# Will this change to a Trainium2 kernel pass its check?

The kernel runs 3 model parts in a row (pe, gru, lumina) on the 8 cores of one Trainium2 chip. It is written with Tile and Bass and kept as a source tree under src/, which a build step joins into one file. The check builds it, runs it in the instruction-level simulator with the race detector on, and compares the outputs with a reference. The source before the change passes.

## The change

~~~diff
--- a/src/common/norm.py
+++ b/src/common/norm.py
@@ -50,8 +50,8 @@
             last = affine(k, line, out[:, i], c[:, i], gain(i), bias(i))
         marks.append((line, last))
     return marks
-def short_norm(k, x_mark, x, xb, ready, c, sq, ln, rstd, chunks, n, width, eps, banks, out, gain, bias, follow):
-    nc, sb, half = k.nc, k.sb, chunks // 2
+def short_norm(k, x_mark, x, xb, ready, c, sq, ln, rstd, chunks, n, width, eps, banks, out, gain, bias, parts, follow):
+    nc, sb = k.nc, k.sb
     wide = lambda column: column.unsqueeze(2).broadcast_to([P, column.shape[1], n])
     row = lambda ap, count=chunks: ap.unsqueeze(1).broadcast_to([P, count, n])
     total = sums(k, [(xb[:, i], *ready) for i in range(chunks)], banks[0], n)
@@ -68,7 +68,7 @@
     yield
     k.dve.after(k.dve, gained)
     k.dve.after(k.act, m)
-    for i, part in enumerate((slice(0, half), slice(half, chunks))):
-        k.dve.chain(nc.vector.tensor_mul(c[:, part], c[:, part], row(rstd, half)))
+    for i, part in enumerate(parts):
+        k.dve.chain(nc.vector.tensor_mul(c[:, part], c[:, part], row(rstd, part.stop - part.start)))
         follow(i, k.dve.mark(nc.vector.tensor_add(out[:, part], c[:, part], wide(bias[:, part]))))
 
--- a/src/lumina/attention.py
+++ b/src/lumina/attention.py
@@ -15,10 +15,11 @@
         maxima[h] = k.dve.mark(nc.vector.reduce_max(out=sb.l_m2[:, 2 * h : 2 * h + 2], in_=ps.rearrange("p (t n) -> p t n", t=TILES), axis=AXIS.X))
     ring = softmax.Pass(BANKS_ROW)
     for h in range(HEADS):
-        rows[h] = softmax.max_rows(k, sb.l_m2[:, 2 * h : 2 * h + 2], maxima[h], TILES, ring, sb.l_qa[64:65, h], k.act)
+        copier = (k.act, k.act, k.dve)[h]
+        rows[h] = copier, softmax.max_rows(k, sb.l_m2[:, 2 * h : 2 * h + 2], maxima[h], TILES, ring, sb.l_qa[64:65, h], copier)
     for h in range(HEADS):
         ps = sb.bank(BANKS_SCORE[h])
-        k.pe.after(k.act, rows[h])
+        k.pe.after(*rows[h])
         for t in range(TILES):
             inst = nc.tensor.matmul(ps[:, t * TOKENS : (t + 1) * TOKENS], lhsT=sb.l_ka[:, h, t * P : (t + 1) * P], rhs=sb.l_qa[:, h], start=True, stop=True)
         k.act.after(k.pe, k.pe.mark(inst))
--- a/src/lumina/config.py
+++ b/src/lumina/config.py
@@ -8,5 +8,6 @@
 EPS = 1e-6
 SCALE = 0.125
 GRU_WIDTH = 768
+PARTS = (slice(0, 8), slice(8, 12))
 SHIFT_A, GAIN_A, GATE_A, SHIFT_M, GAIN_M, GATE_M = range(6)
 
--- a/src/lumina/enter.py
+++ b/src/lumina/enter.py
@@ -17,7 +17,7 @@
     k.dve.after(k.dve, x)
     idle()
     mean = row(sb.bank(BANKS_NORM[0])[:, 0:n])
-    centred = k.dve.mark(nc.vector.scalar_tensor_tensor(out=sb.l_cx[:, :, :], in0=mean, scalar=-1.0 / GRU_WIDTH, in1=sb.l_xT[:, :, :], op0=ALU.mult, op1=ALU.add))
+    centred = k.dve.mark(nc.vector.scalar_tensor_tensor(out=sb.l_cx[:, :, :], in0=mean, scalar=-1.0 / GRU_WIDTH, in1=sb.l_xT[:, 0:XC], op0=ALU.mult, op1=ALU.add))
     k.act.after(k.dve, centred)
     squared = k.act.mark(nc.scalar.activation(out=sb.l_sqx[:, :, :], in_=sb.l_cx[:, :, :], func=ACT.Square))
     total = norm.sums(k, [(sb.l_sqx[:, c], k.act, squared) for c in range(XC)], BANKS_NORM[1], n)
@@ -26,6 +26,9 @@
     k.dve.after(k.dve, centred)
     normed = k.dve.mark(nc.vector.tensor_mul(sb.l_nT[:, :, :], sb.l_cx[:, :, :], row(sb.l_rx[:, 0])))
     k.pool.after(k.dve, normed)
+    k.pool.after(k.pool, k.pool.n)
+    k.pool.after(k.dve, x)
+    k.pool.mark(nc.gpsimd.tensor_copy(sb.l_xT[:, XC:], sb.l_xT[:, 0:XC]))
     k.x.gather("nall", sb.l_nall[:, :, :, :].rearrange("p r c t -> p r (c t)"), sb.l_nT[:, :, :].rearrange("p c t -> p (c t)"), (k.pool, "mod"))
     return x, ((k.act, root), (k.dve, normed))
 def load_angles(k):
--- a/src/lumina/mlp.py
+++ b/src/lumina/mlp.py
@@ -2,7 +2,7 @@
 from src.common.names import ACT, P
 from src.common.warm import warm
 from src.lumina import reduce
-from src.lumina.config import GATE_M, HC, KC, TOKENS
+from src.lumina.config import GATE_M, HC, KC, PARTS, TOKENS
 BANKS_GATE, BANKS_UP, BANKS_DOWN, BANKS_SUM, BANKS_ROWS = (banks.of(n) for n in ("gate", "gated", "part2", "sum2", "rows2"))
 def hidden(k):
     nc, sb = k.nc, k.sb
@@ -13,7 +13,7 @@
         gate, up = sb.bank(BANKS_GATE[j % 2])[:, 0:TOKENS], sb.bank(BANKS_UP[j % 2])[:, 0:TOKENS]
         k.pe.after(k.act, silu.get(j - 2))
         for c in range(KC):
-            k.x.arrived(k.pe, ("h2a", "h2b")[c // 6])
+            k.x.arrived(k.pe, "h2a" if c < PARTS[0].stop else "h2b")
             inst = nc.tensor.matmul(gate, lhsT=sb.l_w_gate[:, c, j * P : (j + 1) * P], rhs=sb.l_h2all[:, :, c], start=(c == 0), stop=(c == KC - 1))
         k.act.after(k.pe, k.pe.mark(inst))
         k.act.after(k.dve, hid.get(j - 2))
@@ -39,22 +39,20 @@
             k.pe.after(k.dve, hid[j])
             inst = nc.tensor.matmul(ps, lhsT=sb.l_w_down[:, j, m * P : (m + 1) * P], rhs=sb.l_hid[:, j], start=(j == 0), stop=(j == HC - 1))
         spreads.append(reduce.spread(k, m, ps, k.pe.mark(inst)))
-        if m % reduce.HALF == reduce.HALF - 1:
-            reduce.send(k, "ff", spreads, "h2b")
+        reduce.send(k, "ff", spreads, "h2b")
     k.dve.after(k.dve, x2_mark)
     k.pe.after(*spreads[8])
     warm(k, BANKS_DOWN[0], 4)
-    for half in range(2):
-        chunks = slice(reduce.HALF * half, reduce.HALF * (half + 1))
+    for half, chunks in enumerate(PARTS):
         reduce.gated(k, "ff", half, BANKS_SUM[half], GATE_M, sb.l_c2[:, chunks])
         y = k.dve.mark(nc.vector.tensor_add(sb.l_y[:, chunks], sb.l_c2[:, chunks], sb.l_x2[:, chunks]))
         warm(k, BANKS_DOWN[0], 2)
         ps = sb.bank_bf(BANKS_ROWS[half])[0:32]
         k.pe.after(k.dve, y)
-        for c in range(reduce.HALF):
-            inst = nc.tensor.transpose(ps[:, c * P : (c + 1) * P], sb.l_y[:, reduce.HALF * half + c], sb.k_ident[:, :])
+        for c in range(reduce.count(half)):
+            inst = nc.tensor.transpose(ps[:, c * P : (c + 1) * P], sb.l_y[:, chunks.start + c], sb.k_ident[:, :])
         line, copy = ((k.act, nc.scalar.copy), (k.dve, nc.vector.tensor_copy))[half]
         line.after(k.pe, k.pe.mark(inst))
-        cols = slice(reduce.HALF * P * half, reduce.HALF * P * (half + 1))
-        follow(half, sb.l_yn[:, cols], (line, line.mark(copy(sb.l_yn[:, cols], ps[:, 0 : reduce.HALF * P]))))
+        cols = slice(P * chunks.start, P * chunks.stop)
+        follow(half, sb.l_yn[:, cols], (line, line.mark(copy(sb.l_yn[:, cols], ps[:, 0 : reduce.count(half) * P]))))
 
--- a/src/lumina/output.py
+++ b/src/lumina/output.py
@@ -2,42 +2,44 @@
 from src.common.names import P
 from src.common.warm import warm
 from src.lumina import mod, reduce
-from src.lumina.config import EPS, GATE_A, KC, OWN, SHIFT_M, TOKENS, WIDTH
+from src.lumina.config import EPS, GATE_A, KC, OWN, PARTS, SHIFT_M, TOKENS, WIDTH
 BANKS, BANKS_SUM, BANKS_NORM, BANK_SPARE = (banks.of(n) for n in ("part", "sum", "l_norm", "warm_wo2"))
 def partials(k, mixed):
     nc, sb = k.nc, k.sb
-    spreads = []
-    for h in range(3):
-        k.pe.after(k.dve, mixed[h])
+    spreads, banks_of = [], lambda m: sb.bank(BANKS[m % 4])[:, 0:TOKENS]
     for i in range(2):
         k.stream.wait(k.pe, f"l_w_o{i}")
+    def product(m, chunk):
+        if m >= 4 and chunk == 0:
+            k.pe.after(*spreads[m - 4])
+        for h in ((0, 1), (2,))[chunk]:
+            k.pe.after(k.dve, mixed[h])
+        w = sb.l_w_o[:, chunk, m * P : (m + 1) * P]
+        return nc.tensor.matmul(banks_of(m), lhsT=w, rhs=sb.l_mix[:, chunk], start=chunk == 0, stop=chunk == 1)
+    for m in range(4):
+        product(m, 0)
     for m in range(KC):
-        ps = sb.bank(BANKS[m % 4])[:, 0:TOKENS]
-        cols = slice(m * P, (m + 1) * P)
         if m >= 4:
-            k.pe.after(*spreads[m - 4])
-        nc.tensor.matmul(ps, lhsT=sb.l_w_o[:, 0, cols], rhs=sb.l_mix[:, 0], start=True, stop=False)
-        mark = k.pe.mark(nc.tensor.matmul(ps, lhsT=sb.l_w_o[:, 1, cols], rhs=sb.l_mix[:, 1], start=False, stop=True))
-        spreads.append(reduce.spread(k, m, ps, mark))
-        if m % reduce.HALF == reduce.HALF - 1:
-            reduce.send(k, "att", spreads, "nall")
+            product(m, 0)
+        mark = k.pe.mark(product(m, 1))
+        spreads.append(reduce.spread(k, m, banks_of(m), mark))
+        reduce.send(k, "att", spreads, "nall")
 def finish(k, x_mark, idle):
     nc, sb = k.nc, k.sb
     idle()
     k.dve.after(k.dve, x_mark)
-    for half in range(2):
-        chunks = slice(reduce.HALF * half, reduce.HALF * (half + 1))
+    for part, chunks in enumerate(PARTS):
         x2 = sb.l_x2[:, chunks]
-        reduce.gated(k, "att", half, BANKS_SUM[half], GATE_A, x2)
-        k.dve.mark(nc.vector.tensor_add(sb.l_x2b[:, chunks], x2, sb.l_xT[:, :, :]))
-        x2_mark = k.dve.mark(nc.vector.tensor_add(x2, x2, sb.l_xT[:, :, :]))
-    def gather(half, mark):
-        chunks = slice(6 * half, 6 * half + 6)
+        reduce.gated(k, "att", part, BANKS_SUM[part], GATE_A, x2)
+        k.dve.mark(nc.vector.tensor_add(sb.l_x2b[:, chunks], x2, sb.l_xT[:, chunks]))
+        x2_mark = k.dve.mark(nc.vector.tensor_add(x2, x2, sb.l_xT[:, chunks]))
+    def gather(part, mark):
+        chunks = PARTS[part]
         k.pool.after(k.dve, mark)
-        k.x.gather(f"h2{'ab'[half]}", sb.l_h2all[:, :, chunks].rearrange("p r c t -> p r (c t)"), sb.l_h2[:, chunks].rearrange("p c t -> p (c t)"), (k.pool, "att1"))
+        k.x.gather(f"h2{'ab'[part]}", sb.l_h2all[:, :, chunks].rearrange("p r c t -> p r (c t)"), sb.l_h2[:, chunks].rearrange("p c t -> p (c t)"), (k.pool, "att1"))
     steps = norm.short_norm(
         k, x2_mark, sb.l_x2[:, :, :], sb.l_x2b[:, :, :], (k.dve, x2_mark - 1), sb.l_c[:, :, :], sb.l_sq2[:, :, :], sb.l_rstd[:, 1], sb.l_rstd[:, 0], KC, OWN, WIDTH,
-        consts.eps(k, EPS), BANKS_NORM, sb.l_h2[:, :, :], sb.l_g2[:, :], mod.vector(k, SHIFT_M, 0, KC), gather,
+        consts.eps(k, EPS), BANKS_NORM, sb.l_h2[:, :, :], sb.l_g2[:, :], mod.vector(k, SHIFT_M, 0, KC), PARTS, gather,
     )
     for count in (4, 8):
         next(steps)
--- a/src/lumina/plan.py
+++ b/src/lumina/plan.py
@@ -30,7 +30,7 @@
     ("l_f3", L0 + 15360, (P, 576), F32, "gru", "l_in"),
     ("l_f4", L0 + 52480, (P, 576), F32, "gru", "l_in"),
     ("l_f5", W0 + 19968, (P, 576), F32, "gru", "l_in"),
-    ("l_xT", L1, (P, 6, 32), BF, "l_in", "l_wo"),
+    ("l_xT", L1, (P, 12, 32), BF, "l_in", "l_wo"),
     ("l_angx", W0 + 84480, (P, 8, 2, 32, 2), BF, "gru", "l_in"),
     ("l_angn", L0 + 7424, (P, 2, 2, 32), BF, "up", "l_in"),
     ("l_cosT", W0 + 86784, (P, 256), BF, "gru", "l_qkv"),
--- a/src/lumina/reduce.py
+++ b/src/lumina/reduce.py
@@ -1,7 +1,8 @@
 from src.common.names import P
 from src.lumina import mod
-from src.lumina.config import KC, OWN
-HALF = KC // 2
+from src.lumina.config import OWN, PARTS
+def count(part):
+    return PARTS[part].stop - PARTS[part].start
 def spread(k, m, ps, mark):
     dst, src = k.sb.l_send[:, :, m], ps.rearrange("p (s t) -> p s t", t=OWN)
     line, copy = ((k.act, k.nc.scalar.copy), (k.dve, k.nc.vector.tensor_copy))[m % 2]
@@ -9,22 +10,22 @@
     k.x.departed(line, k.send_free)
     return line, line.mark(copy(dst, src))
 def send(k, key, spreads, behind):
-    half = len(spreads) // HALF - 1
-    chunks = slice(HALF * half, HALF * (half + 1))
-    for line, mark in spreads[-2:]:
-        k.pool.after(line, mark)
-    dst = k.sb.l_recv[:, :, :].rearrange("p r (m t) -> p r m t", t=OWN)[:, :, chunks].rearrange("p r m t -> p r (m t)")
-    k.x.scatter(f"{key}{half}", dst, k.sb.l_send[:, :, chunks].rearrange("p s m t -> p s (m t)"), (k.pool, behind))
-def total(k, key, half, bank):
-    cols = slice(HALF * OWN * half, HALF * OWN * (half + 1))
-    ps = k.sb.bank(bank)[:, 0 : HALF * OWN]
-    k.x.arrived(k.pe, f"{key}{half}")
+    for i, chunks in enumerate(PARTS):
+        if len(spreads) == chunks.stop:
+            for line, mark in spreads[-2:]:
+                k.pool.after(line, mark)
+            dst = k.sb.l_recv[:, :, :].rearrange("p r (m t) -> p r m t", t=OWN)[:, :, chunks].rearrange("p r m t -> p r (m t)")
+            k.x.scatter(f"{key}{i}", dst, k.sb.l_send[:, :, chunks].rearrange("p s m t -> p s (m t)"), (k.pool, behind))
+def total(k, key, part, bank):
+    cols, n = slice(PARTS[part].start * OWN, PARTS[part].stop * OWN), count(part) * OWN
+    ps = k.sb.bank(bank)[:, 0:n]
+    k.x.arrived(k.pe, f"{key}{part}")
     for r in range(8):
         inst = k.nc.tensor.matmul(ps, lhsT=k.sb.k_ident[:, :], rhs=k.sb.l_recv[:, r, cols], start=(r == 0), stop=(r == 7))
     return ps.rearrange("p (m t) -> p m t", t=OWN), k.pe.mark(inst)
-def gated(k, key, half, bank, which, out):
-    sums, mark = total(k, key, half, bank)
-    gate = mod.vector(k, which, HALF * half, HALF).unsqueeze(2).broadcast_to([P, HALF, OWN])
+def gated(k, key, part, bank, which, out):
+    sums, mark = total(k, key, part, bank)
+    gate = mod.vector(k, which, PARTS[part].start, count(part)).unsqueeze(2).broadcast_to([P, count(part), OWN])
     k.dve.after(k.pe, mark)
     return k.dve.chain(k.nc.vector.tensor_mul(out, sums, gate))
 
--- a/src/pe/output.py
+++ b/src/pe/output.py
@@ -69,7 +69,7 @@
     next(first)
     last = norm.short_norm(
         k, last_mark, sb.pe_x2e[:, :, B], sb.pe_x2b[:, :, B], rounded, sb.pe_cb[:, :, :], sb.pe_sq[:, :, B], sb.pe_rstd[:, 1, B], sb.pe_rstd[:, 0, B], KC, OWN - P,
-        WIDTH, eps, BANKS_NORM_B, sb.pe_h2[:, :, B], vectors.col(k, "pe_g_m", 0, KC), vectors.col(k, "pe_b_m", 0, KC), lambda i, m: ready.append((k.dve, m)),
+        WIDTH, eps, BANKS_NORM_B, sb.pe_h2[:, :, B], vectors.col(k, "pe_g_m", 0, KC), vectors.col(k, "pe_b_m", 0, KC), (slice(0, KC),), lambda i, m: ready.append((k.dve, m)),
     )
     next(last)
     next(first)
--- a/src/schedule.py
+++ b/src/schedule.py
@@ -16,7 +16,7 @@
 def stages(k):
     sb = k.sb
     y0, y1 = Rows(k, "y0", 160, 1024), Rows(k, "y1", 96, 768)
-    y2 = [Rows(k, f"y2{half}", 32, 768) for half in "ab"]
+    y2 = [Rows(k, "y2a", 32, 1024), Rows(k, "y2b", 32, 512)]
     with passage(k, "trunk", plan.trunk_use(sb.rows), (), (y0, y1)):
         y, entry, angles = pe.run(k)
         angles.spread(k)
@@ -25,7 +25,7 @@
         x, free = enter.norm_and_send(k, g, late, lambda: y0_rows.turn(range(4)))
         folded.scale()
         folded.weights()
-        last = rows_of(k, sb.l_xT[:, :, :], (k.dve, x), banks.of("rows1_late"), sb.g_y1[:, 1], k.act)
+        last = rows_of(k, sb.l_xT[:, 0:6], (k.dve, x), banks.of("rows1_late"), sb.g_y1[:, 1], k.act)
         y0_rows.turn(range(4, 8))
         wide, narrow = y0_rows.copy()
         for line, mark in free:
@@ -58,11 +58,11 @@
     y0.store(k, k.outs[0], 10)
     y1.store(k, k.outs[1], 6)
     with passage(k, "tail", plan.TAIL_USE, y2[:1], y2[1:]):
-        mlp_of_lumina.run(k, x2, lambda half, rows, ready: y2[half].send(k, 0, 32, rows, ready))
+        mlp_of_lumina.run(k, x2, lambda part, rows, ready: y2[part].send(k, 0, 32, rows, ready))
         k.x.departed(k.pool, k.x.sent)
         y2[0].arrived(k, k.sp)
-    y2[0].store(k, k.outs[2], 2, slice(0, 768))
+    y2[0].store(k, k.outs[2], 2, slice(0, 1024))
     with passage(k, "last", (), y2[1:]):
         y2[1].arrived(k, k.sp)
-    y2[1].store(k, k.outs[2], 2, slice(768, 1536), (k.nc.sync, k.nc.scalar))
+    y2[1].store(k, k.outs[2], 2, slice(1024, 1536), (k.nc.sync, k.nc.scalar))
 
~~~

## Review

The change widens l_xT from 6 to 12 chunks and splits the lumina exchange into parts of 8 and 4 chunks. Which lines of src/ name l_xT or L1?

~~~text
$ grep -rnE 'l_xT|\bL1\b|\bL0 =|\bW0 =' src
src/gru/plan.py:3:W0 = 4096
src/schedule.py:28:        last = rows_of(k, sb.l_xT[:, :, :], (k.dve, x), banks.of("rows1_late"), sb.g_y1[:, 1], k.act)
src/lumina/output.py:32:        k.dve.mark(nc.vector.tensor_add(sb.l_x2b[:, chunks], x2, sb.l_xT[:, :, :]))
src/lumina/output.py:33:        x2_mark = k.dve.mark(nc.vector.tensor_add(x2, x2, sb.l_xT[:, :, :]))
src/lumina/plan.py:3:W0 = 68608
src/lumina/plan.py:5:L0, L1 = A0, A0 + 29184 + 18048
src/lumina/plan.py:33:    ("l_xT", L1, (P, 6, 32), BF, "l_in", "l_wo"),
src/lumina/plan.py:71:MIDDLE_USE = ("k_mats", "k_eps", "g_yT", "g_y1", "l_mod", "l_g2", "l_recv", "l_x2", "l_xT", "l_x2b", "l_c", "l_sq2", "l_rstd", "l_h2", "l_h2all")
src/lumina/enter.py:13:        x = k.dve.mark(nc.vector.tensor_copy(sb.l_xT[:, chunks], late.banks[i]))
src/lumina/enter.py:14:        parts += [(sb.l_xT[:, c], k.dve, x) for c in range(3 * i, 3 * i + 3)]
src/lumina/enter.py:20:    centred = k.dve.mark(nc.vector.scalar_tensor_tensor(out=sb.l_cx[:, :, :], in0=mean, scalar=-1.0 / GRU_WIDTH, in1=sb.l_xT[:, :, :], op0=ALU.mult, op1=ALU.add))
~~~

The grep listed every line naming l_xT: plan.py 33 and 71, enter.py 13, 14 and 20, output.py 32 and 33, schedule.py 28; L1 is A0 + 29184 + 18048. Widening doubles its bytes from 384 to 768 per partition. What else lies from L1 to L1 + 768 during the phases l_in to l_wo in src/lumina/plan.py?

~~~text
$ cat -n src/lumina/plan.py | sed -n '1,80p'
1	from src.common.names import BF, F32, P
2	from src.pe.plan import A0, W_DN
3	W0 = 68608
4	V0 = 4096
5	L0, L1 = A0, A0 + 29184 + 18048
6	ROWS = (
7	    ("l_w_qkv", W0, (P, 12, 576), BF, "down", "l_qkv"),
8	    ("l_w_o", W0 + 13824, (P, 2, 1536), BF, "down", "l_wo"),
9	    ("l_w_mod", W_DN + 32768, (P, 12, 1152), BF, "att", "wo"),
10	    ("l_w_gate", W0 + 47616, (P, 12, 512), BF, "gru", "l_ff"),
11	    ("l_w_up", W0 + 59904, (P, 12, 512), BF, "gru", "l_ff"),
12	    ("l_w_down", W0 + 72192, (P, 4, 1536), BF, "gru", "l_down"),
13	    ("l_silu", 3264, (P, 12), BF, "start", "wo"),
14	    ("l_modown", 3296, (P, 9), F32, "start", "gru"),
15	    ("l_mod", 3360, (P, 8, 9), F32, "start", "end"),
16	    ("l_g1", 3648, (P, 12), F32, "start", "end"),
17	    ("l_g2", 3712, (P, 12), F32, "start", "end"),
18	    ("l_th", 3776, (P, 12), F32, "start", "gru"),
19	    ("l_c0", 3872, (P, 12), F32, "start", "gru"),
20	    ("l_nT", L0 + 1536, (P, 6, 32), BF, "l_in", "l_in"),
21	    ("l_cx", L0 + 1920, (P, 6, 32), F32, "l_in", "l_in"),
22	    ("l_sqx", L0 + 2688, (P, 6, 32), BF, "l_in", "l_in"),
23	    ("l_rx", L0 + 3072, (P, 2, 32), F32, "l_in", "l_in"),
24	    ("l_nall", L0 + 7680, (P, 8, 6, 32), BF, "up", "l_qkv"),
25	    ("l_sh", 3936, (P, 12), BF, "start", "end"),
26	    ("l_brow", W0 + 22272, (P, 576), BF, "gru", "l_qkv"),
27	    ("l_f0", L0 + 5120, (P, 576), F32, "gru", "l_in"),
28	    ("l_f1", L0 + 10752, (P, 576), F32, "gru", "l_in"),
29	    ("l_f2", L0 + 13056, (P, 576), F32, "gru", "l_in"),
30	    ("l_f3", L0 + 15360, (P, 576), F32, "gru", "l_in"),
31	    ("l_f4", L0 + 52480, (P, 576), F32, "gru", "l_in"),
32	    ("l_f5", W0 + 19968, (P, 576), F32, "gru", "l_in"),
33	    ("l_xT", L1, (P, 6, 32), BF, "l_in", "l_wo"),
34	    ("l_angx", W0 + 84480, (P, 8, 2, 32, 2), BF, "gru", "l_in"),
35	    ("l_angn", L0 + 7424, (P, 2, 2, 32), BF, "up", "l_in"),
36	    ("l_cosT", W0 + 86784, (P, 256), BF, "gru", "l_qkv"),
37	    ("l_sinT", W0 + 87296, (P, 256), BF, "gru", "l_qkv"),
38	    ("l_recv", V0, (P, 8, 384), BF, "l_in", "l_down"),
39	    ("l_h2all", V0 + 6144, (P, 8, 12, 32), BF, "l_in", "l_ff"),
40	    ("l_sq", V0 + 18432, (P, 3, 256), BF, "l_qkv", "l_qkv"),
41	    ("l_rs", V0 + 19968, (P, 3, 256), F32, "l_qkv", "l_qkv"),
42	    ("l_ln", V0 + 23040, (P, 3, 256), F32, "l_qkv", "l_qkv"),
43	    ("l_qg", V0 + 26112, (P, 3, 256), BF, "l_qkv", "l_qkv"),
44	    ("l_t1", V0 + 27648, (P, 3, 256), BF, "l_qkv", "l_qkv"),
45	    ("l_t2", V0 + 29184, (P, 3, 256), BF, "l_qkv", "l_qkv"),
46	    ("l_qa", W_DN + 19456, (P, 3, 256), BF, "gru", "l_att"),
47	    ("l_ka", W_DN + 20992, (P, 3, 256), BF, "gru", "l_att"),
48	    ("l_va", W_DN + 22528, (P, 2, 3, 128), BF, "gru", "l_att"),
49	    ("l_PT", V0 + 35328, (P, 3, 2, 256), BF, "l_att", "l_att"),
50	    ("l_lnr", V0 + 38400, (P, 2, 256), F32, "l_att", "l_att"),
51	    ("l_rl", V0 + 40448, (P, 2, 256), F32, "l_att", "l_att"),
52	    ("l_m2", V0 + 42496, (P, 6), BF, "l_att", "l_att"),
53	    ("l_mix", V0 + 42528, (P, 2, 256), BF, "l_in", "l_wo"),
54	    ("l_send", V0 + 43552, (P, 8, 12, 32), BF, "l_wo", "l_down"),
55	    ("l_x2", V0 + 18432, (P, 12, 32), F32, "l_wo", "l_down"),
56	    ("l_x2b", V0 + 19968, (P, 12, 32), BF, "l_wo", "l_wo"),
57	    ("l_c", V0 + 20736, (P, 12, 32), F32, "l_wo", "l_wo"),
58	    ("l_sq2", V0 + 22272, (P, 12, 32), BF, "l_wo", "l_wo"),
59	    ("l_rstd", V0 + 23040, (P, 2, 32), F32, "l_wo", "l_wo"),
60	    ("l_h2", V0 + 23296, (P, 12, 32), BF, "l_wo", "l_wo"),
61	    ("l_hid", V0 + 24064, (P, 4, 256), BF, "l_ff", "l_down"),
62	    ("l_sg", V0 + 26112, (P, 2, 256), F32, "l_ff", "l_ff"),
63	    ("l_c2", V0 + 28160, (P, 12, 32), F32, "l_down", "l_down"),
64	    ("l_y", V0 + 29696, (P, 12, 32), BF, "l_down", "end"),
65	    ("l_yn", V0 + 30464, (32, 1536), BF, "l_down", "end"),
66	)
67	AFTER_TRUNK = ("l_recv", "l_h2all", "l_PT", "l_lnr", "l_rl", "l_m2", "l_send", "l_x2", "l_x2b", "l_c", "l_sq2", "l_rstd", "l_h2", "l_hid", "l_sg", "l_c2", "l_y", "l_yn", "g_yT")
68	def trunk_use(rows):
69	    return [row[0] for row in rows if row[0] not in AFTER_TRUNK]
70	HEADS_USE = ("k_mats", "k_minus", "pe_y0", "g_hT", "g_w_o", "g_b_o", "g_yT", "l_qa", "l_ka", "l_va", "l_m2", "l_PT", "l_lnr", "l_rl", "l_mix", "l_w_o", "l_send", "l_recv")
71	MIDDLE_USE = ("k_mats", "k_eps", "g_yT", "g_y1", "l_mod", "l_g2", "l_recv", "l_x2", "l_xT", "l_x2b", "l_c", "l_sq2", "l_rstd", "l_h2", "l_h2all")
72	TAIL_USE = (
73	    "k_mats", "l_mod", "l_recv", "l_x2", "l_h2all", "l_w_gate", "l_w_up", "l_w_down", "l_sg", "l_hid", "l_send", "l_c2", "l_y", "l_yn",
74	)
~~~

In src/lumina/plan.py no l_ tile starts from L1 to L1 + 768 except l_xT at line 33, though l_f4 sits at L0 + 52480, which is L1 + 5248. Tiles of other plans may share those bytes; the other plans are still unread. What order do the passages take in src/schedule.py?

~~~text
$ cat -n src/schedule.py | sed -n '1,70p'
1	from concourse import mybir
2	from src.common import banks, tables
3	from src.common.results import Rows
4	from src.common.sections import passage
5	from src.common.warm import warm
6	from src.gru import layer as gru
7	from src.gru.output import rows as rows_of
8	from src.lumina import enter, fold, plan, project
9	from src.lumina import layer as lumina
10	from src.lumina import mlp as mlp_of_lumina
11	from src.pe import layer as pe
12	from src.pe import mlp
13	def run(k):
14	    with k.tc.manual_schedule(engines={mybir.EngineType.SP}):
15	        stages(k)
16	def stages(k):
17	    sb = k.sb
18	    y0, y1 = Rows(k, "y0", 160, 1024), Rows(k, "y1", 96, 768)
19	    y2 = [Rows(k, f"y2{half}", 32, 768) for half in "ab"]
20	    with passage(k, "trunk", plan.trunk_use(sb.rows), (), (y0, y1)):
21	        y, entry, angles = pe.run(k)
22	        angles.spread(k)
23	        ones, folded, y0_rows = enter.blank(k), fold.Fold(k), mlp.RowsOf(k, y)
24	        g, late = gru.run(k, entry, lambda: lumina.prefetch_late(k), folded, angles.make)
25	        x, free = enter.norm_and_send(k, g, late, lambda: y0_rows.turn(range(4)))
26	        folded.scale()
27	        folded.weights()
28	        last = rows_of(k, sb.l_xT[:, :, :], (k.dve, x), banks.of("rows1_late"), sb.g_y1[:, 1], k.act)
29	        y0_rows.turn(range(4, 8))
30	        wide, narrow = y0_rows.copy()
31	        for line, mark in free:
32	            k.pe.after(line, mark)
33	        project.seed(k, folded, (0,))
34	        warm(k, banks.of("warm_in"), 4)
35	        k.pe.after(k.act, narrow)
36	        project.seed(k, folded, (1,))
37	        enter.blank_rows(k)
38	        k.x.arrived(k.pool, "nall")
39	        y0.send(k, 0, 128, sb.pe_y0n[:, 0], (k.act, wide))
40	        y0.send(k, 128, 32, sb.pe_y0n[0:32, 1], (k.act, narrow))
41	        y1.send(k, 64, 32, sb.g_y1[0:32, 1], (k.act, last))
42	        turns, v = project.run(k, folded, angles.mark, ones)
43	    early = gru.Early(k, g)
44	    with passage(k, "heads", plan.HEADS_USE):
45	        lumina.weigh_heads(k, turns, v, early)
46	    def send_early():
47	        mark = early.rows()
48	        warm(k, banks.of("warm_wo2"), 7)
49	        k.x.arrived(k.pool, "att1")
50	        y1.send(k, 0, 64, sb.g_y1[0:64, 0], mark)
51	    with passage(k, "middle", plan.MIDDLE_USE, (y0, y1)):
52	        x2 = lumina.middle(k, x, send_early)
53	        for out in (y0, y1):
54	            out.arrived(k, k.sp)
55	        k.x.arrived(k.sp, "h2b")
56	        warm(k, banks.of("warm_wo2"), 12)
57	        tables.use(k, tables.SILU)
58	    y0.store(k, k.outs[0], 10)
59	    y1.store(k, k.outs[1], 6)
60	    with passage(k, "tail", plan.TAIL_USE, y2[:1], y2[1:]):
61	        mlp_of_lumina.run(k, x2, lambda half, rows, ready: y2[half].send(k, 0, 32, rows, ready))
62	        k.x.departed(k.pool, k.x.sent)
63	        y2[0].arrived(k, k.sp)
64	    y2[0].store(k, k.outs[2], 2, slice(0, 768))
65	    with passage(k, "last", (), y2[1:]):
66	        y2[1].arrived(k, k.sp)
67	    y2[1].store(k, k.outs[2], 2, slice(768, 1536), (k.nc.sync, k.nc.scalar))
~~~

src/schedule.py runs the passages trunk, heads, middle, tail and last. Hazard one is the new bytes of l_xT: L1 is A0 + 47232, so they run from A0 + 47616 to A0 + 48000. Which tiles does src/gru/plan.py place there?

~~~text
$ cat -n src/gru/plan.py | sed -n '1,70p'
1	from src.common.names import BF, F32, P
2	from src.pe.plan import A0, W_DN
3	W0 = 4096
4	G0 = A0 + 29184 + 10240
5	ROWS = (
6	    ("g_w_in", W0, (P, 6, 2304), BF, "down", "gru"),
7	    ("g_w_back", W0 + 27648, (P, 6, 2304), BF, "down", "gru"),
8	    ("g_w_o", W0 + 55296, (P, 6, 768), BF, "down", "l_wo"),
9	    ("g_h", G0, (P, 192), F32, "down", "gru"),
10	    ("g_hs", G0 + 768, (P, 192), F32, "gru", "gru"),
11	    ("g_hb", G0 + 1536, (P, 192), BF, "down", "gru"),
12	    ("g_hT", G0 + 1920, (P, 6, 7, 32), BF, "down", "l_wo"),
13	    ("g_zh", G0 + 4608, (P, 192), F32, "gru", "gru"),
14	    ("g_nu", G0 + 5376, (P, 192), F32, "gru", "gru"),
15	    ("g_zhb", G0 + 6144, (P, 192), BF, "gru", "gru"),
16	    ("g_nub", G0 + 6528, (P, 192), BF, "gru", "gru"),
17	    ("g_b_in", G0 + 6912, (1, 2304), BF, "down", "gru"),
18	    ("g_b_o", G0 + 11520, (1, 768), BF, "down", "l_wo"),
19	    ("g_r", A0 + 25856, (P, 192), F32, "gru", "gru"),
20	    ("g_z", A0 + 26624, (P, 192), F32, "gru", "gru"),
21	    ("g_n", A0 + 27392, (P, 192), F32, "gru", "gru"),
22	    ("g_t", A0 + 28160, (P, 192), F32, "gru", "gru"),
23	    ("g_y1", W_DN + 16384, (P, 2, 768), BF, "gru", "l_wo"),
24	    ("g_yT", A0 + 17664, (P, 6, 64), BF, "gru", "l_wo"),
25	)
~~~

src/gru/plan.py line 17 puts g_b_in at A0 + 39424 + 6912 for 4608 bytes of partition 0 alone, to A0 + 50944, so it covers the new bytes in partition 0 only, and only up to phase gru; g_b_o begins at A0 + 50944. What do the lines of src/pe/plan.py place there?

~~~text
$ cat -n src/pe/plan.py | sed -n '1,60p'
1	from src.common.names import BF, F32, P
2	W_QKV, W_O, W_UP, W_DN, A0 = 4096, 10240, 26624, 92160, 157696
3	X_TILES = W_DN + 45056
4	DN_HEAD = 16
5	ROWS = (
6	    ("w_qkv", W_QKV, (P, 3, 8, P), BF, "start", "qkv"),
7	    ("w_o", W_O, (P, 8, 1024), BF, "start", "wo"),
8	    ("w_up", W_UP, (P, 8, 8, 512), BF, "start", "up"),
9	    ("w_dn", W_DN, (P, DN_HEAD, 1024), BF, "start", "down"),
10	    ("w_dn_tail", W_DN + DN_HEAD * 2048, (P, 32 - DN_HEAD, 1024), BF, "up", "down"),
11	    ("pe_x", X_TILES, (P, 10, 1024), BF, "start", "qkv"),
12	    ("pe_hT", A0, (P, 8, 1280), BF, "start", "qkv"),
13	    ("pe_hn", W_DN + 32768, (P, 4, 1024), BF, "start", "qkv"),
14	    ("pe_qb", A0 + 20736, (P, 2, 2, 512), BF, "start", "qkv"),
15	    ("pe_t1", A0 + 26624, (P, 2, 512), BF, "start", "qkv"),
16	    ("pe_t2", W_DN + 40960, (P, 2, 512), BF, "start", "qkv"),
17	    ("pe_cvb", A0 + 28672, (P, P), F32, "start", "qkv"),
18	    ("pe_qa", A0 + 29184, (P, 2, 1280), BF, "start", "att"),
19	    ("pe_ka", A0 + 34304, (P, 2, 1280), BF, "start", "att"),
20	    ("pe_va", A0 + 39424, (P, 10, 256), BF, "start", "att"),
21	    ("pe_cosT", A0 + 44544, (P, 1280), BF, "start", "qkv"),
22	    ("pe_sinT", A0 + 47104, (P, 1280), BF, "start", "qkv"),
23	    ("pe_mixall", A0 + 49664, (P, 8, 160), BF, "start", "wo"),
24	    ("v_bqkv", A0 + 53504, (1, 3, P), BF, "start", "qkv"),
25	    ("pe_angn", A0 + 52224, (P, 2, 10, 32), BF, "start", "qkv"),
26	    ("pe_angx", W_DN + 43008, (P, 8, 2, 32, 2), BF, "start", "qkv"),
27	    ("pe_PT0", A0, (P, 10, 512), BF, "att", "att"),
28	    ("pe_PT1", A0 + 10240, (P, 10, 512), BF, "att", "att"),
29	    ("pe_m2", A0 + 20480, (P, 2, 4, 2), F32, "att", "att"),
30	    ("pe_m1", A0 + 20608, (P, 2, 4), BF, "att", "att"),
31	    ("pe_ln", A0 + 20672, (P, 512), F32, "att", "att"),
32	    ("pe_rl", A0 + 22720, (P, 512), F32, "att", "att"),
33	    ("pe_mix", A0 + 24768, (P, 8, 160), BF, "att", "wo"),
34	    ("pe_xo", A0 + 44544, (P, 2, 1024), BF, "att", "att"),
35	    ("pe_x2e", W_QKV, (P, 8, 160), F32, "att", "up"),
36	    ("pe_x2", A0, (P, 8, 160), F32, "up", "down"),
37	    ("pe_x2b", A0 + 5120, (P, 8, 160), BF, "wo", "wo"),
38	    ("pe_c", A0 + 7680, (P, 8, 128), F32, "wo", "wo"),
39	    ("pe_cb", A0 + 11776, (P, 8, 32), F32, "wo", "wo"),
40	    ("pe_sq", A0 + 12800, (P, 8, 160), BF, "wo", "wo"),
41	    ("pe_h2", A0 + 15360, (P, 8, 160), BF, "wo", "up"),
42	    ("pe_rstd", A0 + 17920, (P, 2, 160), F32, "wo", "wo"),
43	    ("pe_hid", A0 + 29184, (P, 32, 160), BF, "up", "down"),
44	    ("pe_y0", A0 + 19200, (P, 8, 160), BF, "down", "l_att"),
45	    ("pe_y0n", A0 + 21760, (P, 2, 1024), BF, "down", "l_qkv"),
46	)
~~~

The lines of src/pe/plan.py place pe_sinT and pe_xo over the new bytes, in phases up to att only; pe_hid at A0 + 29184 ends at A0 + 39424. Hazard two is the order of the new Pool copy in enter.norm_and_send against the later readers and the gather. What does the whole function in src/lumina/enter.py do, and what stands ahead of the copy on DVE?

~~~text
$ cat -n src/lumina/enter.py | sed -n '1,60p'
1	from src.common import banks, consts, norm, rope
2	from src.common.lines import Batch
3	from src.common.names import ACT, ALU, P
4	from src.lumina import load
5	from src.lumina.config import EPS, GRU_WIDTH, OWN, XC
6	BANK_ANGLES, BANKS_NORM = banks.of("angles"), banks.of("norm_x")
7	def norm_and_send(k, g, late, idle):
8	    nc, sb = k.nc, k.sb
9	    parts, n = [], OWN
10	    for i in range(2):
11	        chunks = slice(3 * i, 3 * i + 3)
12	        k.dve.after(k.pe, late.add(g, i))
13	        x = k.dve.mark(nc.vector.tensor_copy(sb.l_xT[:, chunks], late.banks[i]))
14	        parts += [(sb.l_xT[:, c], k.dve, x) for c in range(3 * i, 3 * i + 3)]
15	    row = lambda ap: ap.unsqueeze(1).broadcast_to([P, XC, n])
16	    k.dve.after(k.pe, norm.sums(k, parts, BANKS_NORM[0], n))
17	    k.dve.after(k.dve, x)
18	    idle()
19	    mean = row(sb.bank(BANKS_NORM[0])[:, 0:n])
20	    centred = k.dve.mark(nc.vector.scalar_tensor_tensor(out=sb.l_cx[:, :, :], in0=mean, scalar=-1.0 / GRU_WIDTH, in1=sb.l_xT[:, :, :], op0=ALU.mult, op1=ALU.add))
21	    k.act.after(k.dve, centred)
22	    squared = k.act.mark(nc.scalar.activation(out=sb.l_sqx[:, :, :], in_=sb.l_cx[:, :, :], func=ACT.Square))
23	    total = norm.sums(k, [(sb.l_sqx[:, c], k.act, squared) for c in range(XC)], BANKS_NORM[1], n)
24	    root = norm.root(k, BANKS_NORM[1], n, total, GRU_WIDTH, consts.eps(k, EPS), sb.l_rx[:, 1], sb.l_rx[:, 0])
25	    k.dve.after(k.act, root)
26	    k.dve.after(k.dve, centred)
27	    normed = k.dve.mark(nc.vector.tensor_mul(sb.l_nT[:, :, :], sb.l_cx[:, :, :], row(sb.l_rx[:, 0])))
28	    k.pool.after(k.dve, normed)
29	    k.x.gather("nall", sb.l_nall[:, :, :, :].rearrange("p r c t -> p r (c t)"), sb.l_nT[:, :, :].rearrange("p c t -> p (c t)"), (k.pool, "mod"))
30	    return x, ((k.act, root), (k.dve, normed))
31	def load_angles(k):
32	    batch = Batch(k.tc, "l_angles")
33	    load.angles(k, batch)
34	    return batch
35	def spread_angles(k, batch):
36	    sb = k.sb
37	    batch.done(k.pool)
38	    k.pool.after(k.pe, k.down_done)
39	    angles = rope.Tables(sb.l_angx, BANK_ANGLES)
40	    return angles.spread(k, [(sb.l_angn[:, i], out[:, :].rearrange("p (c s b) -> p s c b", s=2, b=16)) for i, out in enumerate((sb.l_cosT, sb.l_sinT))])
41	def blank_rows(k):
42	    k.pool.after(k.pool, k.pool.n)
43	    k.pool.mark(k.nc.gpsimd.memset(k.sb.l_mix[64:128, 1], 0.0))
44	def blank(k):
45	    nc, sb = k.nc, k.sb
46	    k.pool.after(k.pe, k.down_done)
47	    k.pool.after(k.pool, k.pool.n)
48	    nc.gpsimd.memset(sb.l_qa[64:128, :, :], 0.0)
49	    k.pool.chain(nc.gpsimd.memset(sb.l_ka[64:128, :, :], 1.0))
50	    k.pool.chain(nc.gpsimd.memset(sb.l_va[:, :, :, :], 1.0))
51	    return k.pool.mark(nc.gpsimd.memset(sb.l_w_o[64:128, 1], 0.0))
~~~

Line 27 of enter.py ends the DVE work before Pool issues the copy. Hazard three is the marks and waits themselves. Which files in src/common define Line, mark, after and chain?

~~~text
$ grep -rnE '^class |^    def |^def ' src/common
src/common/norm.py:2:def affine(k, line, out, x, scale, shift):
src/common/norm.py:6:def sums(k, parts, bank, n):
src/common/norm.py:12:def root(k, bank, n, mark, width, eps, ln, rstd):
src/common/norm.py:19:def finish(steps):
src/common/norm.py:25:def feature_norm(k, x, x_mark, parts, c, sq, ln, rstd, chunks, n, width, eps, banks, out, gain, bias):
src/common/norm.py:53:def short_norm(k, x_mark, x, xb, ready, c, sq, ln, rstd, chunks, n, width, eps, banks, out, gain, bias, follow):
src/common/warm.py:1:def warm(k, bank, count):
src/common/arena.py:6:def row_bytes(shape, dtype):
src/common/arena.py:11:def clash(a, b):
src/common/arena.py:16:class Arena:
src/common/arena.py:17:    def __init__(self, nc, rows):
src/common/arena.py:28:    def whole(self, names):
src/common/arena.py:31:    def bank(self, first, count=1):
src/common/arena.py:33:    def bank_bf(self, first, count=1):
src/common/sections.py:3:def passage(k, name, uses, rows=(), sends=()):
src/common/banks.py:54:def checked(rows):
src/common/banks.py:63:def of(name):
src/common/lines.py:1:class Line:
src/common/lines.py:2:    def __init__(self, tc, engine, name):
src/common/lines.py:7:    def mark(self, inst):
src/common/lines.py:11:    def chain(self, inst):
src/common/lines.py:15:    def after(self, line, value):
src/common/lines.py:19:class Batch:
src/common/lines.py:20:    def __init__(self, tc, name):
src/common/lines.py:22:    def load(self, engine, out, in_):
src/common/lines.py:26:    def done(self, line):
src/common/stream.py:2:class Stream:
src/common/stream.py:3:    def __init__(self, tc, sp):
src/common/stream.py:8:    def push(self, key, out, in_, free=(), most=LANES):
src/common/stream.py:17:    def pieces(self, key, parts, free=(), most=LANES):
src/common/stream.py:21:    def each(self, loads, most, chunks, free=()):
src/common/stream.py:25:    def wait(self, line, key):
src/common/stream.py:29:    def arrived(self, line, i):
src/common/tables.py:5:def use(k, name):
src/common/results.py:2:class Rows:
src/common/results.py:3:    def __init__(self, k, name, rows, width):
src/common/results.py:7:    def send(self, k, at, n, src, *ready):
src/common/results.py:13:    def arrived(self, k, line):
src/common/results.py:18:    def store(self, k, out, blocks, cols=slice(None), queues=()):
src/common/consts.py:12:def tables():
(75 lines in all)
~~~

The definitions of Line are in src/common/lines.py. What exactly do mark, chain and after do there?

~~~text
$ cat -n src/common/lines.py | sed -n '1,30p'
1	class Line:
2	    def __init__(self, tc, engine, name):
3	        self.e, self.name = engine, name
4	        self.sem = tc.alloc_semaphore(f"line_{name}")
5	        self.n = 0
6	        self.seen = {}
7	    def mark(self, inst):
8	        inst.then_inc(self.sem, 1)
9	        self.n += 1
10	        return self.n
11	    def chain(self, inst):
12	        value = self.mark(inst)
13	        self.after(self, value)
14	        return value
15	    def after(self, line, value):
16	        if value and self.seen.get(line.name, 0) < value:
17	            self.e.wait_ge(line.sem, value)
18	            self.seen[line.name] = value
19	class Batch:
20	    def __init__(self, tc, name):
21	        self.name, self.sem, self.n = name, tc.alloc_semaphore(f"batch_{name}"), 0
22	    def load(self, engine, out, in_):
23	        engine.dma_start(out=out, in_=in_).then_inc(self.sem, 16)
24	        self.n += 16
25	        return self
26	    def done(self, line):
27	        if line.seen.get(self.name, 0) < self.n:
28	            line.e.wait_ge(self.sem, self.n)
29	            line.seen[self.name] = self.n
~~~

A Line's after makes its engine wait for a count on the semaphore of the Line passed to it, unless that count was already seen, and remembers it; chain marks and then waits on its own Line. PSUM banks are the second memory that the change touches, since a part of 8 chunks takes more columns. Which banks do part, sum, l_norm, warm_wo2, part2, sum2, rows2, gate and gated use, and when?

~~~text
$ cat -n src/common/banks.py | sed -n '1,75p'
1	from src.common.stages import STAGES
2	ROWS = (
3	    ("tile", (0, 1), "start", "qkv", ()),
4	    ("q", (2,), "start", "qkv", ()),
5	    ("k", (3,), "start", "qkv", ()),
6	    ("pair", (4, 5), "start", "qkv", ()),
7	    ("v", (6,), "start", "qkv", ()),
8	    ("spare", (7,), "start", "qkv", ()),
9	    ("max", (0, 1, 2), "att", "att", ()),
10	    ("max_first", (1, 2, 3, 4), "att", "att", ("max",)),
11	    ("score", (3, 4, 5), "att", "att", ("max_first",)),
12	    ("out", (6, 7), "att", "att", ()),
13	    ("own", (1, 2), "att", "att", ("max", "max_first")),
14	    ("mod", (0,), "att", "att", ("max",)),
15	    ("wo", (0, 1, 2, 3), "wo", "wo", ()),
16	    ("norm_b", (0, 1), "wo", "wo", ("wo",)),
17	    ("wo_b", (6,), "wo", "wo", ()),
18	    ("norm", (4, 5), "wo", "wo", ()),
19	    ("warm_wo", (3,), "wo", "wo", ("wo",)),
20	    ("up", (0, 1, 2, 3, 6, 7, 4, 5), "up", "up", ()),
21	    ("down", (0, 1, 2, 3), "down", "down", ()),
22	    ("rows0", (4, 7), "gru_out", "gru_out", ()),
23	    ("gate_rx", (0, 1), "gru", "gru", ()),
24	    ("gate_z", (2, 3), "gru", "gru", ()),
25	    ("gate_h", (4,), "gru", "gru", ()),
26	    ("state", (5, 6), "down", "gru", ()),
27	    ("warm_gru", (7,), "gru", "gru", ()),
28	    ("shift", (7, 3), "gru", "gru", ("gate_z", "warm_gru")),
29	    ("angles", (1,), "gru", "gru", ("gate_rx",)),
30	    ("late", (1, 3), "gru", "gru_out", ("gate_rx", "gate_z", "shift", "angles")),
31	    ("norm_x", (0, 2), "gru_out", "l_in", ()),
32	    ("rows1_late", (5,), "gru_out", "l_in", ()),
33	    ("warm_in", (3,), "l_in", "l_in", ()),
34	    ("pack", (0, 1, 2), "l_qkv", "l_qkv", ()),
35	    ("mean", (3, 4, 5), "l_qkv", "l_qkv", ()),
36	    ("l_v", (6, 7), "l_qkv", "l_qkv", ()),
37	    ("l_score", (0, 1, 2), "l_att", "l_att", ()),
38	    ("l_max", (3, 4, 5), "l_att", "l_att", ()),
39	    ("l_out", (3, 4, 5), "l_att", "l_att", ("l_max",)),
40	    ("l_row", (6, 7), "l_att", "l_att", ()),
41	    ("warm_att", (7,), "l_att", "l_att", ("l_row",)),
42	    ("early", (7,), "l_att", "l_att", ("l_row", "warm_att")),
43	    ("part", (0, 1, 2, 6), "l_wo", "l_wo", ()),
44	    ("sum", (7, 0), "l_wo", "l_wo", ("part",)),
45	    ("rows1_early", (2,), "l_wo", "l_wo", ("part",)),
46	    ("l_norm", (3, 4), "l_wo", "l_wo", ()),
47	    ("warm_wo2", (5,), "l_wo", "l_wo", ()),
48	    ("gate", (0, 2), "l_ff", "l_ff", ()),
49	    ("gated", (1, 6), "l_ff", "l_ff", ()),
50	    ("part2", (3, 4, 5, 7), "l_down", "l_down", ()),
51	    ("sum2", (0, 6), "l_down", "l_down", ()),
52	    ("rows2", (1, 2), "l_down", "l_down", ()),
53	)
54	def checked(rows):
55	    stage, table = STAGES.index, {}
56	    for i, (name, banks, first, last, _) in enumerate(rows):
57	        for other, others, a, b, _ in rows[:i]:
58	            meet = stage(first) <= stage(b) and stage(a) <= stage(last) and set(banks) & set(others)
59	            assert not meet or other in rows[i][4], (other, name)
60	        table[name] = banks
61	    return table
62	TABLE = checked(ROWS)
63	def of(name):
64	    banks = TABLE[name]
65	    return banks[0] if len(banks) == 1 else banks
~~~

The change in attention.py moves one copy from Act to DVE, and the one in output.py lets output products start before the third head is mixed. What orders the score, maxima, exponent and mix steps in src/lumina/attention.py?

~~~text
$ cat -n src/lumina/attention.py | sed -n '1,75p'
1	from src.common import banks, softmax
2	from src.common.names import ACT, AXIS, P
3	from src.lumina.config import HEADS, SCALE, TILES, TOKENS
4	BANKS_MAX, BANKS_ROW, BANKS_SCORE, BANKS_OUT = (banks.of(n) for n in ("l_max", "l_row", "l_score", "l_out"))
5	def run(k, turns, v, beside, idle):
6	    nc, sb = k.nc, k.sb
7	    maxima, rows, probs, done = {}, {}, {}, {}
8	    turns[2].hold(k.pe)
9	    k.pe.after(k.act, v)
10	    for h in range(HEADS):
11	        ps = sb.bank(BANKS_MAX[h])
12	        for t in range(TILES):
13	            inst = nc.tensor.matmul(ps[:, t * TOKENS : (t + 1) * TOKENS], lhsT=sb.l_qa[:, h, t * P : (t + 1) * P], rhs=sb.l_ka[:, h], start=True, stop=True)
14	        k.dve.after(k.pe, k.pe.mark(inst))
15	        maxima[h] = k.dve.mark(nc.vector.reduce_max(out=sb.l_m2[:, 2 * h : 2 * h + 2], in_=ps.rearrange("p (t n) -> p t n", t=TILES), axis=AXIS.X))
16	    ring = softmax.Pass(BANKS_ROW)
17	    for h in range(HEADS):
18	        rows[h] = softmax.max_rows(k, sb.l_m2[:, 2 * h : 2 * h + 2], maxima[h], TILES, ring, sb.l_qa[64:65, h], k.act)
19	    for h in range(HEADS):
20	        ps = sb.bank(BANKS_SCORE[h])
21	        k.pe.after(k.act, rows[h])
22	        for t in range(TILES):
23	            inst = nc.tensor.matmul(ps[:, t * TOKENS : (t + 1) * TOKENS], lhsT=sb.l_ka[:, h, t * P : (t + 1) * P], rhs=sb.l_qa[:, h], start=True, stop=True)
24	        k.act.after(k.pe, k.pe.mark(inst))
25	        probs[h] = k.act.mark(nc.scalar.activation(out=sb.l_PT[:, h].rearrange("p t n -> p (t n)"), in_=ps, func=ACT.Exp, scale=SCALE))
26	    for h in range(HEADS):
27	        k.pe.after(k.dve, maxima[h])
28	        beside(h)
29	        for t in range(TILES):
30	            done[h] = softmax.value_unit(k, sb.bank(BANKS_OUT[h])[:, 0:TOKENS], sb.l_va[:, t, h], sb.l_PT[:, h, t], probs[h], t == 0, t == TILES - 1)
31	    idle()
32	    mixed = {}
33	    for group in ((0, 1), (2,)):
34	        slot = group[0] // 2
35	        for h in group:
36	            mine, sums = softmax.halves(h == 1)
37	            k.act.after(k.pe, done[h])
38	            inst = softmax.log(k, sb.l_lnr[mine, slot], sb.bank(BANKS_OUT[h])[sums, 0:TOKENS])
39	        k.act.chain(inst)
40	        rows = slice(0, 64 * len(group))
41	        k.dve.after(k.act, k.act.mark(softmax.inverse(k, sb.l_rl[rows, slot], sb.l_lnr[rows, slot])))
42	        for h in group:
43	            mine = softmax.halves(h == 1)[0]
44	            k.dve.after(k.pe, done[h])
45	            mixed[h] = k.dve.mark(nc.vector.tensor_mul(sb.l_mix[mine, h // 2], sb.bank(BANKS_OUT[h])[mine, 0:TOKENS], sb.l_rl[mine, slot]))
46	    return mixed
~~~

The part banks are (0,1,2,6). Open hazards: the DVE row copy and its ring bank, and bank reuse by Early. Which lines of src/common/softmax.py form max_rows and Pass?

~~~text
$ grep -rnE '.*' src/common/softmax.py
1:from src.common.names import ACT, AXIS, P
2:class Pass:
3:    def __init__(self, banks):
4:        self.banks, self.count, self.written, self.read = banks, 0, {}, {}
5:    def take(self, k):
6:        u = self.count
7:        self.count += 1
8:        if u >= len(self.banks):
9:            k.pe.after(*self.read[u - len(self.banks)])
10:        return u, self.banks[u % len(self.banks)]
11:def max_unit(k, ring, q, keys, k0, n, out):
12:    nc = k.nc
13:    u, bank = ring.take(k)
14:    ps = k.sb.bank(bank, -(-n // 512))
15:    for at in range(0, n, 512):
16:        m = min(512, n - at)
17:        inst = nc.tensor.matmul(ps[:, at : at + m], lhsT=q, rhs=keys[:, k0 + at : k0 + at + m], start=True, stop=True)
18:    ring.written[u] = k.pe.mark(inst)
19:    k.dve.after(k.pe, ring.written[u])
20:    ring.read[u] = (k.dve, k.dve.mark(nc.vector.reduce_max(out=out, in_=ps[:, 0:n], axis=AXIS.X)))
21:def max_rows(k, m, mark, count, ring, q_row, copier):
22:    nc = k.nc
23:    u, bank = ring.take(k)
24:    ps = k.sb.bank(bank)[64:65, 0 : count * P]
25:    k.pe.after(k.dve, mark)
26:    for i in range(count):
27:        inst = nc.tensor.matmul(ps[:, i * P : (i + 1) * P], lhsT=m[:, i : i + 1], rhs=k.sb.k_minus[:, :], start=True, stop=True)
28:    ring.written[u] = k.pe.mark(inst)
29:    copier.after(k.pe, ring.written[u])
30:    copy = nc.scalar.copy if copier is k.act else nc.vector.tensor_copy
31:    ring.read[u] = (copier, copier.mark(copy(q_row, ps)))
32:    return ring.read[u][1]
33:def score_unit(k, ring, q, keys, n, scale, probs, probs_free):
34:    nc = k.nc
35:    u, bank = ring.take(k)
36:    ps = k.sb.bank(bank)[:, 0 : len(keys) * n].rearrange("p (t n) -> p t n", n=n)
37:    for t, tile in enumerate(keys):
38:        inst = nc.tensor.matmul(ps[:, t], lhsT=tile, rhs=q, start=True, stop=True)
39:    ring.written[u] = k.pe.mark(inst)
40:    k.act.after(k.pe, ring.written[u])
(52 lines in all)
~~~

max_rows takes the copier and its ring records it. Next the arena, which decides whether the wider l_xT is accepted: does src/common/arena.py compare tile bytes and phases, and how wide is bank_bf?

~~~text
$ grep -rnE '.*' src/common/arena.py
1:from src.common.names import BF, F32, P
2:from src.common.stages import STAGES
3:FIRST, END = 16512, 229344
4:BANK = 512
5:WIDTH = {BF: 2, F32: 4}
6:def row_bytes(shape, dtype):
7:    n = WIDTH[dtype]
8:    for d in shape[1:]:
9:        n *= d
10:    return n
11:def clash(a, b):
12:    (_, at_a, shape_a, type_a, from_a, to_a), (_, at_b, shape_b, type_b, from_b, to_b) = a, b
13:    bytes_meet = at_a < at_b + row_bytes(shape_b, type_b) and at_b < at_a + row_bytes(shape_a, type_a)
14:    stage = STAGES.index
15:    return bytes_meet and stage(from_a) <= stage(to_b) and stage(from_b) <= stage(to_a)
16:class Arena:
17:    def __init__(self, nc, rows):
18:        self.rows = list(rows)
19:        for i, a in enumerate(self.rows):
20:            assert a[1] % 32 == 0 and FIRST + a[1] + row_bytes(a[2], a[3]) <= END, a
21:            for b in self.rows[:i]:
22:                assert not clash(a, b), (a, b)
23:        self._whole = {}
24:        for name, at, shape, dtype, _, _ in self.rows:
25:            self._whole[name] = nc.alloc_sbuf_tensor_at(name, list(shape), dtype, offset=FIRST + at)
26:            setattr(self, name, self._whole[name])
27:        self._psum = nc.alloc_psum_tensor("psum_banks", [P, 8 * BANK], F32)
28:    def whole(self, names):
29:        shapes = {name: shape for name, _, shape, _, _, _ in self.rows}
30:        return [*(self._whole[n][tuple(slice(None) for _ in shapes[n])] for n in names), self._psum[:, :]]
31:    def bank(self, first, count=1):
32:        return self._psum[:, first * BANK : (first + count) * BANK]
33:    def bank_bf(self, first, count=1):
34:        return self.bank(first, count).bitcast(BF)
~~~

Arena compares bytes and stages. A size rule of the exchange stays open, with the group check and Early's unread body. Does the changed kernel pass the build, the race detector and the comparison?

## Verdict

1. The change doubles l_xT, makes parts of 8 and 4 chunks, moves one row copy to DVE and starts four output products before mixed[2].
2. Memory: l_xT now covers A0+47232 to A0+48000. g_b_in, pe_sinT and pe_xo meet it in bytes but end by phase gru; g_b_o starts at A0+50944. arena.clash checks this.
3. The Pool copy follows normed, hence x. blank_rows waits for Pool's whole count before att0 is sent; DVE reads after PE's wait for att0.
4. Banks 0, 1, 2 were read by exponents on Act, ahead of the Act inverse that mixed[0] on DVE waits for; bank 6 was read by the row copies, and PE waits on rows[2], now on DVE. Ring and return value follow the copier. Banks 3, 4, 5 are not among the part banks.
5. h2a is awaited for chunks 0 to 7 and h2b from chunk 8, as gathered.
6. Sizes: 8 chunks fill 1024 bytes of a sum bank and exactly 2048 of a rows2 bank; buffers of 1024 and 512 columns match the stores.
7. Open: exchange size rules, the group check for four open banks, and Early's body. Each likely holds: y0 already sends 1024 columns, and separate banks were used.

Forecast: passes.

## The check

~~~text
tile_stack_pe_gru_lumina.py: 47 modules, 2161 lines
Relative error of output 0 in the simulator: 2.944e-03
Relative error of output 1 in the simulator: 4.073e-03
Relative error of output 2 in the simulator: 4.555e-03
1 passed
~~~

## What the pass rests on

The kernel passes, with relative errors below 4.6e-03, though the run does not show why. The wait on mixed[2], which the change moves into product just before chunk 1, stands out. Which lines of src/ read or write l_mix, so that any other order between DVE and PE can be seen?

~~~text
$ grep -rnE 'l_mix|mixed|def product|\[chunk\]' src
src/pe/first.py:37:    def product(self, i, which):
src/pe/project.py:36:def product(k, s, i, chunk, which):
src/gru/output.py:30:    def product(self, i, m, lhs, c):
src/gru/steps.py:31:def products(k, g, s):
src/common/rope.py:35:def products(k, raw, raw_mark, cos, sin, t1, t2, free):
src/lumina/output.py:7:def partials(k, mixed):
src/lumina/output.py:12:    def product(m, chunk):
src/lumina/output.py:15:        for h in ((0, 1), (2,))[chunk]:
src/lumina/output.py:16:            k.pe.after(k.dve, mixed[h])
src/lumina/output.py:18:        return nc.tensor.matmul(banks_of(m), lhsT=w, rhs=sb.l_mix[:, chunk], start=chunk == 0, stop=chunk == 1)
src/lumina/layer.py:16:    mixed = attention.run(k, turns, v, early.seed, early.make)
src/lumina/layer.py:18:    output.partials(k, mixed)
src/lumina/project.py:17:def product(k, i, fold):
src/lumina/plan.py:53:    ("l_mix", V0 + 42528, (P, 2, 256), BF, "l_in", "l_wo"),
src/lumina/plan.py:70:HEADS_USE = ("k_mats", "k_minus", "pe_y0", "g_hT", "g_w_o", "g_b_o", "g_yT", "l_qa", "l_ka", "l_va", "l_m2", "l_PT", "l_lnr", "l_rl", "l_mix", "l_w_o", "l_send", "l_recv")
src/lumina/enter.py:46:    k.pool.mark(k.nc.gpsimd.memset(k.sb.l_mix[64:128, 1], 0.0))
src/lumina/attention.py:33:    mixed = {}
src/lumina/attention.py:46:            mixed[h] = k.dve.mark(nc.vector.tensor_mul(sb.l_mix[mine, h // 2], sb.bank(BANKS_OUT[h])[mine, 0:TOKENS], sb.l_rl[mine, slot]))
src/lumina/attention.py:47:    return mixed
~~~

The l_mix lines tell which engine touches it. How does lib/concourse raise RaceCondition, and is it checked per access?

~~~text
$ grep -rnE 'RaceCondition|potentially conflicting with|vector.clock|happens.before' lib/concourse
(library or docs, not printed)
~~~

enter.py 46 and attention.py 46 are the l_mix writers among the lines listed, output.py 18 the reading product, and output.py 16 its wait on mixed[h]. The second grep did not show how accesses are checked. Does the kernel fail when chunk 1 loses that wait?

The change starts four products of chunk 0 once heads 0 and 1 are mixed, and leaves the wait on mixed[2] to the chunk 1 product at src/lumina/output.py lines 15 and 16. That wait orders the DVE multiply that writes rows 0 to 63 of l_mix slot 1 before the PE matmul that reads them. Without it PE knows mixed[1] alone, which is the earlier DVE mark, so the first chunk 1 product reads head 2 with no order after its write.

~~~diff
--- a/src/lumina/output.py
+++ b/src/lumina/output.py
@@ -12,7 +12,7 @@
     def product(m, chunk):
         if m >= 4 and chunk == 0:
             k.pe.after(*spreads[m - 4])
-        for h in ((0, 1), (2,))[chunk]:
+        for h in ((0, 1), ())[chunk]:
             k.pe.after(k.dve, mixed[h])
         w = sb.l_w_o[:, chunk, m * P : (m + 1) * P]
         return nc.tensor.matmul(banks_of(m), lhsT=w, rhs=sb.l_mix[:, chunk], start=chunk == 0, stop=chunk == 1)
~~~

The run should fail with a data race: RaceCondition on l_mix between the DVE multiply for head 2 and the PE matmul of chunk 1, unless the check for bytes of another tensor stops the read first.

~~~text
tile_stack_pe_gru_lumina.py: 47 modules, 2161 lines
E   concourse.bass_interp.WorkerRaceCondition: Worker process crashed during simulation: 1 (exit code 1), 2 (exit code 1), 3 (exit code 1), 4 (exit code 1), 5 (exit code 1), 6 (exit code 1), 7 (exit code 1), 8 (exit code 1)
E   Worker 1 raised bass_rust.RaceCondition: Single-core race (core 0)
E   READ(timed_kernel/l_mix_222) without proper synchronization with prior op WRITE(timed_kernel/l_mix_222) which is DVE instruction #258, but this READ is only synchronized with DVE instructions through #257.
E   Prior Instruction I-4040 : DVE TensorTensor wait:S[line_pe]>=332 out=[dt.bfloat16@timed_kernel/l_mix_222_set+256:[[512, 64], [1, 256]]] in=[dt.float32@psum_banks_set+2560:[[4096, 64], [1, 256]], dt.float32@timed_kernel/l_rl_220_set+256:[[512, 64], [1, 256]]] op=AluOpType.mult  update:S[line_dve]++1 layer=timed_kernel
E   Current Instruction I-4051 :  PE Matmult out=[dt.float32@psum_banks_set:[[4096, 128], [1, 256]]] in=[dt.bfloat16@timed_kernel/l_mix_222_set+256:[[512, 128], [1, 256]], dt.bfloat16@timed_kernel/l_w_o_177_set+1536:[[3072, 128], [1, 128]]] start_tensor_calc=False stop_tensor_calc=True tile_size=(128, 128) tile_position=(0, 0)  update:S[line_pe]++1 layer=timed_kernel
E   Prior WRITE AP: PhysicalAccessPattern(ap=[[512, 64], [1, 256]], offset=256, dtype=dt.bfloat16, dynamic_ap_info=None, memref='timed_kernel/l_mix_222', memsetref='timed_kernel/l_mix_222_set', shape_register=None, bass_ap=None)
E   Current READ AP: PhysicalAccessPattern(ap=[[512, 128], [1, 256]], offset=256, dtype=dt.bfloat16, dynamic_ap_info=None, memref='timed_kernel/l_mix_222', memsetref='timed_kernel/l_mix_222_set', shape_register=None, bass_ap=None)
E   Shadow view of prior WRITE:2297
E   Shadow view of current READ:2299
E   Prior Instruction Traceback:
E     File "test_sim_stack_pe_gru_lumina.py", line 1161, in test_tile_stack_pe_gru_lumina
E       _rtest()
E     File "test_sim_stack_pe_gru_lumina.py", line 867, in test_tile_stack_pe_gru_lumina
E       _ret = tile_stack_pe_gru_lumina_kernel(tc, ins, outs)
E     File "src/main.py:36, in tile_stack_pe_gru_lumina_kernel
E       schedule__run(k)
E     File "src/schedule.py:15, in schedule__run
E       schedule__stages(k)
E     File "src/schedule.py:45, in schedule__stages
E       lumina_layer__weigh_heads(k, turns, v, early)
E     File "src/lumina/layer.py:16, in lumina_layer__weigh_heads
E       mixed = lumina_attention__run(k, turns, v, early.seed, early.make)
E     File "src/lumina/attention.py:46, in lumina_attention__run
E       mixed[h] = k.dve.mark(nc.vector.tensor_mul(sb.l_mix[mine, h // 2], sb.bank(lumina_attention__BANKS_OUT[h])[mine, 0:lumina_config__TOKENS], sb.l_rl[mine, slot]))
E   Current Instruction Traceback:
E     File "test_sim_stack_pe_gru_lumina.py", line 1161, in test_tile_stack_pe_gru_lumina
E       _rtest()
E     File "test_sim_stack_pe_gru_lumina.py", line 867, in test_tile_stack_pe_gru_lumina
E       _ret = tile_stack_pe_gru_lumina_kernel(tc, ins, outs)
E     File "src/main.py:36, in tile_stack_pe_gru_lumina_kernel
E       schedule__run(k)
E     File "src/schedule.py:15, in schedule__run
E       schedule__stages(k)
E     File "src/schedule.py:45, in schedule__stages
E       lumina_layer__weigh_heads(k, turns, v, early)
E     File "src/lumina/layer.py:18, in lumina_layer__weigh_heads
E       lumina_output__partials(k, mixed)
E     File "src/lumina/output.py:24, in lumina_output__partials
E       mark = k.pe.mark(product(m, 1))
E     File "src/lumina/output.py:18, in product
E       return nc.tensor.matmul(banks_of(m), lhsT=w, rhs=sb.l_mix[:, chunk], start=chunk == 0, stop=chunk == 1)
E   caused by RuntimeError: in instruction I-4051: OpDebugInfo(OpDebugInfoData { op_name: None, tensorizer_id: None, filename: Some("tile_stack_pe_gru_lumina.py"), lineno: Some(1259), bass_funcname: Some("lumina_output__partials.<locals>.product"), kernel_name: Some("test_tile_stack_pe_gru_lumina:timed_kernel"), 
E   (The other workers' errors are in this exception's `raised`, and on stderr.)
1 failed
~~~

## Why

In src/lumina/output.py the changed kernel issues the chunk 0 products for m = 0 to 3 after PE's waits for mixed[0] and mixed[1], and leaves the wait for mixed[2] to the chunk 1 product. That wait, on DVE's semaphore line_dve, orders the multiply in src/lumina/attention.py that writes head 2 into slot 1 of l_mix before the PE matmul that reads the slot. With this wait taken away, worker 1 raised RaceCondition: the read was synchronized with DVE through #257, while the write was #258. The runs do not isolate the wider l_xT, the 8 and 4 chunk parts or the row copy on DVE; they passed together. Before the change and in the version that passed, PE waited for head 2's mark before reading slot 1, and the version without that wait raced.

Read before the verdict: src/lumina/plan.py:1-80, src/schedule.py:1-70, src/gru/plan.py:1-70, src/pe/plan.py:1-60, src/lumina/enter.py:1-60, src/common/lines.py:1-30, src/common/banks.py:1-75, src/lumina/attention.py:1-75.
